# Will this change to a Trainium2 kernel pass its check?

The kernel runs 3 model parts in a row (beit, dsv2, gptneo) on the 8 cores of one Trainium2 chip. It is written with Tile and Bass and kept as a source tree under src/, which a build step joins into one file. The check builds it, runs it in the instruction-level simulator with the race detector on, and compares the outputs with a reference. The source before the change passes.

## The change

~~~diff
--- a/src/beit/finish.py
+++ b/src/beit/finish.py
@@ -32,11 +32,11 @@
         if p:
             latents.project(nc, arena, parts(t)[p - 1], d, s, p - 1)
             squares(nc, arena, c, t, s, p - 1)
-            warm(nc, arena, c, SUM[p - 1], 2)
+            warm(nc, arena, c, SUM[p - 1], 1)
+    squares(nc, arena, c, t, s, 3).then_inc(s.pe, 1)
     for last in latents.project(nc, arena, parts(t)[3], d, s, 3):
         last.then_inc(s.pe, 1)
-    squares(nc, arena, c, t, s, 3).then_inc(s.pe, 1)
-    nc.scalar.wait_ge(s.pe, 7)
+    nc.scalar.wait_ge(s.pe, 5)
     inv_root(nc, s, 0, t.rinv[:], arena.bank(6, 64), c.eps6[:], 1.0 / 1024)
     r = d.small[0:64, 0:1]
     inv_root(nc, s, 2, r, arena.bank(7, 1, rows=64), c.eps6[0:64, :], 1.0 / 1024)
--- a/src/beit/out_proj.py
+++ b/src/beit/out_proj.py
@@ -6,6 +6,7 @@
 from src.common.order import NUMBER
 from src.common.pe import accumulate, turn
 from src.common.sems import RING
+from src.common.warm import warm
 ALU = mybir.AluOpType
 ACT = mybir.ActivationFunctionType
 def spread(nc, arena, c, bank, row, stop=True):
@@ -54,6 +55,7 @@
     both, gap, var = arena.bank(2, 2), t.small[:, 0:1], t.small[:, 1:2]
     nc.tensor.wait_ge(s.dve, dve)
     nc.tensor.matmul(both, c.halves[:], t.aggr[:, 0, :], start=True, stop=True).then_inc(s.pe, 1)
+    warm(nc, arena, c, 6, 5)
     nc.vector.wait_ge(s.pe, pe + 1)
     nc.vector.tensor_tensor(gap, t.aggr[:, 0, 0:1], both[:, 0:1], ALU.subtract).then_inc(s.dve, 1)
     nc.vector.wait_ge(s.dve, dve + 1)
--- a/src/beit/stages.py
+++ b/src/beit/stages.py
@@ -47,7 +47,7 @@
         nc.sync.wait_ge(s.pe, 1)
         sp = k.load(done, "dsv2.wqr", "dsv2.wqr")
         sp = stream.own(nc, s, done, dsv2_loads.own_tiles(k.d, k.ins, k.on_sp), k.d.wkvo, sp)
-        k.load(done, "beit.wo", "dsv2.grow", sp)
+        k.load(done, "beit.wo", "dsv2.lift", sp)
         warm(nc, arena, c, 5, 12)
         at = norm_in.run(nc, arena, c, t, s)
         done.update({(s.dve, at[2] - 1): [c.cols_a[:]], (s.dve, at[2]): [c.cols_b[:]]})
@@ -69,7 +69,7 @@
             k.load(done, "beit.wup", "beit.wdn")
             warm(nc, arena, c, 6, 8)
             at = out_proj.project(nc, arena, c, t, s)
-            warm(nc, arena, c, 6, 8)
+            warm(nc, arena, c, 6, 12)
             at = out_proj.norm(nc, arena, c, t, s, at)
             done.update({(s.act, at[1] - 1): [t.hs0[:]], (s.dve, at[2] - 1): [t.hs1[:]], (s.act, at[1]): [t.hs2[:]], (s.dve, at[2]): [t.hs3[:]]})
             at = out_proj.turn_residual(nc, arena, c, t, s, at)
@@ -83,8 +83,8 @@
         done = {}
         with tc.tile_critical(name="beit_mlp", done=done):
             nc.sync.wait_ge(s.pe, 1)
-            k.load(done, "dsv2.lift", "dsv2.wg0")
-            warm(nc, arena, c, 6, 6)
+            k.load(done, "dsv2.wg0", "dsv2.wg0")
+            warm(nc, arena, c, 6, 1)
             at = mlp.up(nc, arena, c, t, s)
             done[(s.pe, at[0])] = [t.wup[:], *[x[:] for x in mlp.landing(t)]]
             at = mlp.down(nc, arena, t, s, at)
@@ -102,6 +102,8 @@
     done = {}
     with tc.tile_critical(name="beit_end", done=done):
         nc.scalar.preload_act_table_set("natural_log_exp_and_others")
+        nc.sync.wait_ge(s.pe, 1)
+        k.load(done, "dsv2.wg2", "dsv2.wo")
         at = finish.run(nc, arena, c, t, k.d, s)
         done.update({(s.dve, 2 * p + 1): [y[:]] for p, y in enumerate(finish.parts(t))})
         done[(s.act, 2)] = [t.rinv[:]]
--- a/src/common/order.py
+++ b/src/common/order.py
@@ -1,10 +1,10 @@
 ORDER = (
     "beit.x0", "beit.x1", "beit.x2", "beit.x3", "beit.wq", "beit.wk", "beit.wv", "beit.hank0", "beit.hank1",
-    "dsv2.wqr", "beit.wo", "beit.bor", "beit.lsr", "dsv2.cos", "dsv2.sin", "dsv2.grow",
+    "dsv2.wqr", "beit.wo", "beit.bor", "beit.lsr", "dsv2.cos", "dsv2.sin", "dsv2.grow", "dsv2.lift",
     "beit.wup", "beit.wdn",
-    "dsv2.lift", "dsv2.wg0",
-    "gptneo.k0", "gptneo.k1", "dsv2.wo", "dsv2.wu0",
-    "dsv2.wg2", "dsv2.wu2",
+    "dsv2.wg0",
+    "dsv2.wg2", "dsv2.wo",
+    "gptneo.k0", "gptneo.k1", "dsv2.wu0", "dsv2.wu2",
     "dsv2.wg1", "dsv2.wu1", "dsv2.sg1", "dsv2.su1", "dsv2.wd0", "dsv2.wd1", "dsv2.wd2", "dsv2.wd3",
     "gptneo.wq", "gptneo.wk", "gptneo.wv", "gptneo.v0", "gptneo.v1", "gptneo.wo",
 )
--- a/src/dsv2/stages.py
+++ b/src/dsv2/stages.py
@@ -14,7 +14,8 @@
     with tc.collective(replica_groups=EVERY, shared_outs=[x[:] for x in (t.lat, t.mix0, t.mix1)], sems=3) as cc:
         done = {}
         with tc.tile_critical(name="dsv2_entry", done=done):
-            warm(nc, arena, c, 4, 6)
+            nc.sync.wait_ge(s.pe, 3)
+            k.load(done, "gptneo.k0", "dsv2.wu2")
             at = latents.norm(nc, arena, c, t, s)
             query.piece(nc, arena, t, 0)
             query.piece(nc, arena, t, 1)
@@ -25,13 +26,11 @@
             done[(s.dve, at[2])] = [arena.banks[3][:]]
             at = query.last_piece(nc, arena, t, s, at)
             settle(done, s, at, [t.wqc, t.latn, t.ktmp, t.krot, t.kcs, t.small, t.hT, t.rall, t.rq, t.qn, t.qr, t.qtab,
-                                 c.eye, c.ones, c.ones32, c.cols_b, c.eps6, *[arena.banks[i] for i in (1, 2, 4, 7)]])
+                                 c.eye, c.ones32, c.cols_b, c.eps6, *[arena.banks[i] for i in (1, 2, 4, 7)]])
         gather(cc, 2, beit.flat(t.lat), t.lsrc[:].rearrange("p k c -> p (k c)"))
         beit.rows(k)
         done = {}
         with tc.tile_critical(name="dsv2_mix", done=done):
-            nc.sync.wait_ge(s.pe, 1)
-            k.load(done, "gptneo.k0", "dsv2.wu0")
             at = lift.run(nc, arena, c, t, s, k.on_dve)
             at, first = mix.run(nc, arena, c, t, s, at)
             done[(s.act, first)] = [t.mixs0[:]]
@@ -46,8 +45,6 @@
     with tc.collective(replica_groups=EVERY, shared_outs=[x[:] for x in (t.xg0, t.xg1, t.ssall)], sems=4) as cc:
         done = {}
         with tc.tile_critical(name="dsv2_out", done=done):
-            nc.sync.wait_ge(s.pe, 1)
-            k.load(done, "dsv2.wg2", "dsv2.wu2")
             warm(nc, arena, c, 3, 8)
             at = out_proj.run(nc, arena, c, t, s)
             done.update({(s.dve, 1): [t.xgs0[:]], (s.dve, 2): [t.xgs1[:]], (s.dve, 5): [t.xgs2[:]], (s.dve, 7): [t.x2T[:]]})
--- a/src/dsv2/weights.py
+++ b/src/dsv2/weights.py
@@ -53,7 +53,7 @@
     out = arena.bank16(7)
     nc.tensor.wait_ge(s.dve, 1)
     turn(nc, out, (t.cs[:, i, :] for i in range(3)), c.eye).then_inc(s.pe, 1)
-    warm(nc, arena, c, 6, 8)
+    warm(nc, arena, c, 6, 10)
     nc.vector.wait_ge(s.pe, 1)
     nc.vector.tensor_copy(t.gates[:, 0, :], gates)
     nc.vector.tensor_copy(t.gates[0:64, 1, :], gates[0:64, :])
~~~

## Review

The diff moves the square sums ahead of the last latent projection in src/beit/finish.py and lowers the scalar wait on s.pe from 7 to 5. This look reads that file to find which increments reach that count and which banks the projections, squares and warm calls use.

~~~text
$ cat -n src/beit/finish.py | sed -n '1,60p'
1	from concourse import mybir
2	from src.common.consts import first_column
3	from src.common.norms import inv_root
4	from src.common.pe import accumulate, empty
5	from src.common.warm import warm
6	from src.dsv2 import latents
7	ALU = mybir.AluOpType
8	SUM, ROWS = (1, 2, 4, 5), (6, 0, 5, 3)
9	def parts(t):
10	    return t.y0p0, t.y0p1, t.y0p2, t.y0p3
11	def piece(nc, arena, c, t, s, p):
12	    ls = first_column("beit_ls_m")
13	    y, part, ks = arena.bank(SUM[p], 128), (t.yall0, t.yall1, t.yall2, t.yall3)[p], slice(2 * p, 2 * p + 2)
14	    own = parts(t)[p]
15	    accumulate(nc, y, ((c.eye[:], part[:, r, :, :]) for r in range(8))).then_inc(s.pe, 1)
16	    nc.vector.wait_ge(s.pe, p + 1)
17	    for k in (2 * p, 2 * p + 1):
18	        last = nc.vector.scalar_tensor_tensor(own[:, k % 2, :], y[:, (k % 2) * 64:(k % 2 + 1) * 64], c.cols_a[:, ls + k:ls + k + 1],
19	                                              t.x1bT[:, k, :], ALU.mult, ALU.add)
20	    last.then_inc(s.dve, 1)
21	    nc.vector.wait_ge(s.dve, 2 * p + 1)
22	    nc.vector.tensor_tensor(t.sq[:, ks, :], own[:], own[:], ALU.mult).then_inc(s.dve, 1)
23	def squares(nc, arena, c, t, s, p):
24	    nc.tensor.wait_ge(s.dve, 2 * p + 2)
25	    for k in (2 * p, 2 * p + 1):
26	        row = nc.tensor.matmul(arena.bank(6, 64), c.ones[:], t.sq[:, k, :], start=k == 0, stop=k == 7)
27	        col = nc.tensor.matmul(arena.bank(7, 1, rows=64), t.sq[:, k, :], c.ones[:, 0:1], start=k == 0, stop=k == 7)
28	    return col
29	def run(nc, arena, c, t, d, s):
30	    for p in range(4):
31	        piece(nc, arena, c, t, s, p)
32	        if p:
33	            latents.project(nc, arena, parts(t)[p - 1], d, s, p - 1)
34	            squares(nc, arena, c, t, s, p - 1)
35	            warm(nc, arena, c, SUM[p - 1], 2)
36	    for last in latents.project(nc, arena, parts(t)[3], d, s, 3):
37	        last.then_inc(s.pe, 1)
38	    squares(nc, arena, c, t, s, 3).then_inc(s.pe, 1)
39	    nc.scalar.wait_ge(s.pe, 7)
40	    inv_root(nc, s, 0, t.rinv[:], arena.bank(6, 64), c.eps6[:], 1.0 / 1024)
41	    r = d.small[0:64, 0:1]
42	    inv_root(nc, s, 2, r, arena.bank(7, 1, rows=64), c.eps6[0:64, :], 1.0 / 1024)
43	    return 7, 4, 8, 0
44	def rows(nc, arena, c, t, pieces, s):
45	    for i, bank in enumerate(ROWS):
46	        tp = arena.bank16(bank)
47	        for k in range(8):
48	            for r in range(2):
49	                last = nc.tensor.transpose(tp[64 * r:64 * r + 64, k * 128:(k + 1) * 128], pieces[k // 2][:, 2 * i + r, k % 2, :], c.eye[:])
50	        last.then_inc(s.pe, 1)
51	        (nc.scalar if i == 1 else nc.vector).wait_ge(s.pe, i + 1)
52	        empty(nc, s, i == 1, row_tiles(t)[i][:], tp)
53	    return 4, 1, 3, 0
54	def row_tiles(t):
55	    return t.yrow0, t.yrow1, t.yrow2, t.yrow3
~~~

Lines 15 and 36-39 show four increments of s.pe from piece, then those of the projection and of squares; with squares moved first, its increment is the fifth. The return at line 43 still names 7. This look reads src/beit/stages.py, also in the diff: where do the moved loads and the semaphores of each critical block stand?

~~~text
$ cat -n src/beit/stages.py | sed -n '1,80p'
1	from src.beit import attention as mix
2	from src.beit import finish, loads, mlp, norm_in, out_proj, qkv
3	from src.common import consts, stream
4	from src.common.exchange import EVERY, gather, scatter
5	from src.common.sems import settle
6	from src.common.warm import warm
7	from src.dsv2 import loads as dsv2_loads
8	from src.dsv2 import start as dsv2
9	def flat(x):
10	    return x[:].rearrange("p r k c -> p r (k c)")
11	def start(k):
12	    nc, c, s, t, d = k.nc, k.c, k.s, k.b, k.d
13	    nc.scalar.preload_act_table_set("natural_log_exp_and_others")
14	    done = {}
15	    with k.tc.tile_critical(name="loads_in", done=done):
16	        consts.load_first(nc, c, s, k.ins)
17	        k.load(done, "beit.x0", "beit.hank1")
18	        consts.load_columns(nc, c, s, k.ins)
19	        k.on_sp = nc.sync.partition_id()
20	        nc.sync.nop().then_inc(s.sp, 1)
21	        nc.scalar.nop().then_inc(s.act, 1)
22	        done.update({(s.sp, 10): [c.rows_a[:], c.rows_b[:]], (s.act, 1): [c.first[:]]})
23	    with k.tc.tile_critical(name="pid_dve", done={(s.dve, 1): []}):
24	        k.on_dve = nc.vector.partition_id()
25	        nc.vector.nop().then_inc(s.dve, 1)
26	    consts.build(nc, c)
27	    done = {}
28	    with k.tc.tile_critical(name="own", done=done):
29	        out_proj.choose(nc, c, t, s, k.on_dve)
30	        done[(s.dve, 2)] = [t.sel[:], c.eye[:]]
31	def vectors(k):
32	    arena, c, s, t, done = k.arena, k.c, k.s, k.b, {}
33	    with k.tc.tile_critical(name="beit_vec", done=done):
34	        at = out_proj.vectors(k.nc, arena, c, t, s)
35	        settle(done, s, at, [t.lsa, t.lsr, t.bls, c.cols_a, c.ones, arena.banks[3]])
36	def own_rows(k):
37	    nc, s, t, done = k.nc, k.s, k.b, {}
38	    with k.tc.tile_critical(name="beit_own", done=done):
39	        out_proj.own_rows(nc, k.arena, t).then_inc(s.pe, 1)
40	        k.pid = nc.gpsimd.partition_id()
41	        nc.gpsimd.nop().then_inc(s.pool, 1)
42	        done.update({(s.pe, 1): [t.sel[:], t.x[:], k.arena.banks[5][:]], (s.pool, 1): []})
43	def attention(k):
44	    nc, tc, arena, c, s, t = k.nc, k.tc, k.arena, k.c, k.s, k.b
45	    done = {}
46	    with tc.tile_critical(name="beit_in", done=done):
47	        nc.sync.wait_ge(s.pe, 1)
48	        sp = k.load(done, "dsv2.wqr", "dsv2.wqr")
49	        sp = stream.own(nc, s, done, dsv2_loads.own_tiles(k.d, k.ins, k.on_sp), k.d.wkvo, sp)
50	        k.load(done, "beit.wo", "dsv2.grow", sp)
51	        warm(nc, arena, c, 5, 12)
52	        at = norm_in.run(nc, arena, c, t, s)
53	        done.update({(s.dve, at[2] - 1): [c.cols_a[:]], (s.dve, at[2]): [c.cols_b[:]]})
54	        at = qkv.run(nc, arena, c, t, s, at)
55	        at = mix.run(nc, arena, c, t, s, at)
56	        settle(done, s, at, [t.x, t.h, t.hT, t.stats, t.aggr, t.small, t.wq, t.wk, t.wv, t.qT, t.kT, t.v, t.p, t.pt, t.mixT, t.hank,
57	                             t.gb, c.eye, c.flip, c.ones, c.first, c.rows_a, c.rows_b, c.eps6, *arena.banks])
58	def feed_forward(k):
59	    nc, tc, arena, c, s, t = k.nc, k.tc, k.arena, k.c, k.s, k.b
60	    land = [t.mixr, *mlp.landing(t), t.yall0, t.yall1, t.yall2, t.yall3, k.d.hT, k.d.rall, k.d.wkv]
61	    with tc.collective(replica_groups=EVERY, shared_outs=[x[:] for x in land], sems=15) as cc:
62	        scatter(cc, 0, t.mixr[:], t.mixT[:], "R p (S c) -> S p R c")
63	        own_rows(k)
64	        vectors(k)
65	        dsv2.fold_query(k)
66	        done = {}
67	        with tc.tile_critical(name="beit_out", done=done):
68	            nc.sync.wait_ge(s.pe, 1)
69	            k.load(done, "beit.wup", "beit.wdn")
70	            warm(nc, arena, c, 6, 8)
71	            at = out_proj.project(nc, arena, c, t, s)
72	            warm(nc, arena, c, 6, 8)
73	            at = out_proj.norm(nc, arena, c, t, s, at)
74	            done.update({(s.act, at[1] - 1): [t.hs0[:]], (s.dve, at[2] - 1): [t.hs1[:]], (s.act, at[1]): [t.hs2[:]], (s.dve, at[2]): [t.hs3[:]]})
75	            at = out_proj.turn_residual(nc, arena, c, t, s, at)
76	            settle(done, s, at, [t.mixr, t.wo, t.lsa, t.bor, t.x1, t.stats, t.aggr, t.small, t.hn, t.x1bT, t.bls, c.eye, c.eye32, c.halves, c.ones,
77	                                 c.cols_a, c.eps6, *[arena.banks[i] for i in (0, 2, 3, 4, 5, 6, 7)]])
78	        for p, (dst, src) in enumerate(zip(mlp.landing(t), (t.hs0, t.hs1, t.hs2, t.hs3))):
79	            gather(cc, (1, 2, 13, 14)[p], flat(dst), src[:].rearrange("p k c -> p (k c)"), hold=p == 3)
80	        dsv2.tables(k)
~~~

Lines 46-50 and 67-69 show the loads behind sync waits on s.pe; beit_end was not reached in that output. This look reads the rest of src/beit/stages.py for it: which tiles does it settle, and does c.ones stay tracked there?

~~~text
$ cat -n src/beit/stages.py | sed -n '81,130p'
81	        dsv2.fold_own(k)
82	        gather(cc, 12, k.d.wkv[:], k.d.wkvs[:])
83	        done = {}
84	        with tc.tile_critical(name="beit_mlp", done=done):
85	            nc.sync.wait_ge(s.pe, 1)
86	            k.load(done, "dsv2.lift", "dsv2.wg0")
87	            warm(nc, arena, c, 6, 6)
88	            at = mlp.up(nc, arena, c, t, s)
89	            done[(s.pe, at[0])] = [t.wup[:], *[x[:] for x in mlp.landing(t)]]
90	            at = mlp.down(nc, arena, t, s, at)
91	            for p, y in enumerate((t.ysrc0, t.ysrc1, t.ysrc2, t.ysrc3)):
92	                done.setdefault((s.act, at[1] - 6 + 2 * p), []).append(y[:])
93	            settle(done, s, at, [t.wdn, t.hid, c.cols_a, c.ones, c.eye, *arena.banks])
94	        for p in range(4):
95	            scatter(cc, 3 + p, flat((t.yall0, t.yall1, t.yall2, t.yall3)[p]), flat((t.ysrc0, t.ysrc1, t.ysrc2, t.ysrc3)[p]))
96	        last_sums(k)
97	        for p, (dst, src) in enumerate(zip(dsv2.landing(k), finish.parts(t))):
98	            gather(cc, 7 + p, flat(dst), src[:].rearrange("p k c -> p (k c)"))
99	        gather(cc, 11, k.d.rall[:], t.rinv[0:1, :])
100	def last_sums(k):
101	    nc, tc, arena, c, s, t = k.nc, k.tc, k.arena, k.c, k.s, k.b
102	    done = {}
103	    with tc.tile_critical(name="beit_end", done=done):
104	        nc.scalar.preload_act_table_set("natural_log_exp_and_others")
105	        at = finish.run(nc, arena, c, t, k.d, s)
106	        done.update({(s.dve, 2 * p + 1): [y[:]] for p, y in enumerate(finish.parts(t))})
107	        done[(s.act, 2)] = [t.rinv[:]]
108	        settle(done, s, at, [t.yall0, t.yall1, t.yall2, t.yall3, t.x1bT, t.sq, k.d.wkv, k.d.small,
109	                             c.eye, c.ones, c.cols_a, c.eps6, *arena.banks])
110	def rows(k):
111	    arena, t, s, done, pieces = k.arena, k.b, k.s, {}, dsv2.landing(k)
112	    with k.tc.tile_critical(name="beit_rows", done=done):
113	        at = finish.rows(k.nc, arena, k.c, t, pieces, s)
114	        settle(done, s, at, [k.d.hT, *finish.row_tiles(t), k.c.eye, *[arena.banks[i] for i in finish.ROWS]])
115	def output(k):
116	    for i, rows in enumerate(finish.row_tiles(k.b)):
117	        k.out(k.outs[0][i * 128:(i + 1) * 128, :], rows[:])
~~~

The diff also gives dsv2_entry a sync wait for s.pe at 3 and drops c.ones from its settle list. This look reads the critical blocks in src/dsv2/stages.py: which calls increment s.pe there, and which tiles are settled?

~~~text
$ cat -n src/dsv2/stages.py | sed -n '1,65p'
1	from contextlib import contextmanager
2	from src.beit import stages as beit
3	from src.beit.finish import row_tiles as beit_rows
4	from src.common.counts import Counts, finish
5	from src.common.exchange import EVERY, credit, gather, hold, scatter
6	from src.common.sems import settle
7	from src.common.warm import warm
8	from src.dsv2 import attention as mix
9	from src.dsv2.config import HALVES
10	from src.dsv2 import down as out_sums, experts as hidden, finish as total, latents, lift, out_proj, query
11	from src.gptneo import stages as gptneo
12	def attention(k):
13	    nc, tc, arena, c, s, t = k.nc, k.tc, k.arena, k.c, k.s, k.d
14	    with tc.collective(replica_groups=EVERY, shared_outs=[x[:] for x in (t.lat, t.mix0, t.mix1)], sems=3) as cc:
15	        done = {}
16	        with tc.tile_critical(name="dsv2_entry", done=done):
17	            warm(nc, arena, c, 4, 6)
18	            at = latents.norm(nc, arena, c, t, s)
19	            query.piece(nc, arena, t, 0)
20	            query.piece(nc, arena, t, 1)
21	            at = latents.turn(nc, arena, c, t, s, at)
22	            done[(s.dve, at[2])] = [t.lsrc[:], arena.banks[0][:], arena.banks[5][:]]
23	            query.piece(nc, arena, t, 2)
24	            at = query.roots(nc, arena, c, t, s, at)
25	            done[(s.dve, at[2])] = [arena.banks[3][:]]
26	            at = query.last_piece(nc, arena, t, s, at)
27	            settle(done, s, at, [t.wqc, t.latn, t.ktmp, t.krot, t.kcs, t.small, t.hT, t.rall, t.rq, t.qn, t.qr, t.qtab,
28	                                 c.eye, c.ones, c.ones32, c.cols_b, c.eps6, *[arena.banks[i] for i in (1, 2, 4, 7)]])
29	        gather(cc, 2, beit.flat(t.lat), t.lsrc[:].rearrange("p k c -> p (k c)"))
30	        beit.rows(k)
31	        done = {}
32	        with tc.tile_critical(name="dsv2_mix", done=done):
33	            nc.sync.wait_ge(s.pe, 1)
34	            k.load(done, "gptneo.k0", "dsv2.wu0")
35	            at = lift.run(nc, arena, c, t, s, k.on_dve)
36	            at, first = mix.run(nc, arena, c, t, s, at)
37	            done[(s.act, first)] = [t.mixs0[:]]
38	            settle(done, s, at, [t.lat, t.latv, t.lift, t.kn, t.v, t.qn, t.qr, t.p, t.pt, t.small, t.mixs1, t.hT, t.resid, t.residg,
39	                                 c.eye, c.mask, c.cols_b, *arena.banks])
40	        for h, (dst, src) in enumerate(((t.mix0, t.mixs0), (t.mix1, t.mixs1))):
41	            gather(cc, h, dst[:], src[:])
42	        for h in range(2):
43	            gptneo.keys(k, h)
44	def experts(k):
45	    nc, tc, arena, c, s, t = k.nc, k.tc, k.arena, k.c, k.s, k.d
46	    with tc.collective(replica_groups=EVERY, shared_outs=[x[:] for x in (t.xg0, t.xg1, t.ssall)], sems=4) as cc:
47	        done = {}
48	        with tc.tile_critical(name="dsv2_out", done=done):
49	            nc.sync.wait_ge(s.pe, 1)
50	            k.load(done, "dsv2.wg2", "dsv2.wu2")
51	            warm(nc, arena, c, 3, 8)
52	            at = out_proj.run(nc, arena, c, t, s)
53	            done.update({(s.dve, 1): [t.xgs0[:]], (s.dve, 2): [t.xgs1[:]], (s.dve, 5): [t.xgs2[:]], (s.dve, 7): [t.x2T[:]]})
54	            settle(done, s, at, [t.wo, t.mix0, t.mix1, t.resid, t.residg, t.sq, t.ssrow, c.ones, c.eye, c.cols_b,
55	                                 *[arena.banks[i] for i in (0, 1, 2, 3, 4)]])
56	        for i, tokens in enumerate(HALVES):
57	            gather(cc, i, t.xg0[:, :, tokens], (t.xgs0, t.xgs1)[i][:])
58	        gather(cc, 2, t.xg1[:], t.xgs2[:])
59	        gather(cc, 3, t.ssall[:], t.ssrow[:], "R p c -> S (R p) c")
60	    done = {}
61	    with tc.tile_critical(name="dsv2_x2rows", done=done):
62	        at = total.residual_rows(nc, arena, c, t, s)
63	        settle(done, s, at, [t.x2T, t.x2n, c.eye32, arena.banks[5], arena.banks[6]])
64	    done = {}
65	    with tc.tile_critical(name="dsv2_up", done=done):
~~~

Line 108 and its settle list show c.ones tracked in beit_end, and dsv2_entry now starts loads from gptneo.k0 to dsv2.wu2. Open hazards: memory under the earlier loads, the s.pe counts, the sync queue, the use of c.ones in dsv2_entry. The tiles t.yall0 and t.x1bT of the settle list need an address. This look asks where src/beit/plan.py, likely their plan, places them.

~~~text
$ cat -n src/beit/plan.py | sed -n '1,75p'
1	from src.common.arena import BF16, F32
2	TABLE = {
3	    "beit.wq": ("early", 0, [128, 8, 128], BF16),
4	    "beit.wk": ("early", 2048, [128, 8, 128], BF16),
5	    "beit.wv": ("early", 4096, [128, 8, 128], BF16),
6	    "beit.wo": ("early", 6144, [128, 8, 1024], BF16),
7	    "beit.wup": ("early", 22528, [128, 8, 512], BF16),
8	    "beit.wdn": ("early", 30720, [128, 4, 1024], BF16),
9	    "beit.hank": ("early", 38912, [128, 2, 896], BF16),
10	    "beit.x": ("down", 0, [128, 4, 1024], BF16),
11	    "beit.h": ("down", 8192, [128, 4, 1024], BF16),
12	    "beit.hT": ("down", 16384, [128, 8, 512], BF16),
13	    "beit.qT": ("down", 24576, [128, 512], BF16),
14	    "beit.kT": ("down", 25600, [128, 512], BF16),
15	    "beit.v": ("down", 26624, [128, 4, 128], BF16),
16	    "beit.mixT": ("down", 27648, [128, 512], BF16),
17	    "beit.pt": ("down", 8192, [128, 2, 4, 512], BF16),
18	    "beit.p": ("act", 2048, [128, 3, 512], BF16),
19	    "beit.x1": ("down", 16384, [128, 512], F32),
20	    "beit.hn": ("down", 18432, [128, 512], BF16),
21	    "beit.lsa": ("up", 1024, [128, 512], BF16),
22	    "beit.bor": ("up", 2048, [1, 1024], BF16),
23	    "beit.lsr": ("up", 4096, [1, 1024], BF16),
24	    "beit.hs0": ("act", 8192, [128, 2, 64], BF16),
25	    "beit.hs1": ("act", 8448, [128, 2, 64], BF16),
26	    "beit.hs2": ("act", 8704, [128, 2, 64], BF16),
27	    "beit.hs3": ("act", 8960, [128, 2, 64], BF16),
28	    "beit.x1bT": ("act", 9216, [128, 8, 64], F32),
29	    "beit.hall0": ("up", 10240, [128, 8, 2, 64], BF16),
30	    "beit.hall1": ("up", 12288, [128, 8, 2, 64], BF16),
31	    "beit.hall2": ("up", 14336, [128, 8, 2, 64], BF16),
32	    "beit.hall3": ("up", 16384, [128, 8, 2, 64], BF16),
33	    "beit.yall0": ("up", 18432, [128, 8, 2, 64], BF16),
34	    "beit.yall1": ("up", 20480, [128, 8, 2, 64], BF16),
35	    "beit.yall2": ("up", 22528, [128, 8, 2, 64], BF16),
36	    "beit.yall3": ("up", 24576, [128, 8, 2, 64], BF16),
37	    "beit.mixr": ("up", 26624, [128, 8, 64], BF16),
38	    "beit.ysrc0": ("down", 8192, [128, 8, 2, 64], BF16),
39	    "beit.ysrc1": ("down", 10240, [128, 8, 2, 64], BF16),
40	    "beit.ysrc2": ("down", 12288, [128, 8, 2, 64], BF16),
41	    "beit.ysrc3": ("down", 14336, [128, 8, 2, 64], BF16),
42	    "beit.hid": ("down", 24576, [128, 4, 512], BF16),
43	    "beit.y0p0": ("act", 8192, [128, 2, 64], BF16),
44	    "beit.y0p1": ("act", 8448, [128, 2, 64], BF16),
45	    "beit.y0p2": ("act", 8704, [128, 2, 64], BF16),
46	    "beit.y0p3": ("act", 8960, [128, 2, 64], BF16),
47	    "beit.yrow0": ("act", 8448, [128, 1024], BF16),
48	    "beit.yrow1": ("act", 10496, [128, 1024], BF16),
49	    "beit.yrow2": ("raw", 27648, [128, 1024], BF16),
50	    "beit.yrow3": ("const", 7296, [128, 1024], BF16),
51	    "beit.sq": ("act", 6656, [128, 8, 64], BF16),
52	    "beit.rinv": ("act", 7680, [128, 64], F32),
53	    "beit.sel": ("act", 7168, [128, 4, 64], BF16),
54	    "beit.stats": ("act", 13312, [128, 4, 2, 6], F32),
55	    "beit.aggr": ("act", 13504, [128, 4, 2], F32),
56	    "beit.small": ("act", 13568, [128, 64], F32),
57	    "beit.gb": ("act", 13856, [128, 2, 8], F32),
58	    "beit.bls": ("act", 13824, [128, 8], F32),
59	}
~~~

The stages lines list wo, lift, lat, latn and x1bT as live in different blocks but give no address for any of them. This look reads src/dsv2/plan.py, likely the plan beside those stages: at which offsets do wg2, wo, wu0, wu2 and lift lie, and which tiles share their bytes?

~~~text
$ cat -n src/dsv2/plan.py | sed -n '1,75p'
1	from src.common.arena import BF16, F32
2	TABLE = {
3	    "dsv2.wqr": ("raw", 0, [128, 16, 384], BF16),
4	    "dsv2.wkv": ("raw", 12288, [128, 8, 576], BF16),
5	    "dsv2.wkvo": ("raw", 21504, [128, 2, 576], BF16),
6	    "dsv2.wkvs": ("raw", 23808, [128, 576], BF16),
7	    "dsv2.wqc": ("attn", 0, [128, 8, 512], BF16),
8	    "dsv2.lift": ("attn", 17408, [128, 4, 512], BF16),
9	    "dsv2.wo": ("attn", 21504, [128, 16, 256], BF16),
10	    "dsv2.wg": ("gate", 0, [128, 16, 880], BF16),
11	    "dsv2.wu": ("up", 0, [128, 16, 880], BF16),
12	    "dsv2.wd": ("down", 0, [128, 7, 2048], BF16),
13	    "dsv2.half": ("act", 2048, [128, 3, 384], F32),
14	    "dsv2.halfo": ("act", 2048, [128, 576], F32),
15	    "dsv2.gown": ("const", 9984, [128, 2], F32),
16	    "dsv2.qtab": ("const", 3200, [128, 384], F32),
17	    "dsv2.cs": ("const", 4736, [128, 3, 128], BF16),
18	    "dsv2.kcs": ("const", 5504, [64, 128], BF16),
19	    "dsv2.cst": ("const", 7296, [128, 2, 96], BF16),
20	    "dsv2.tab": ("const", 7680, [128, 384], BF16),
21	    "dsv2.town": ("const", 8448, [128, 64], BF16),
22	    "dsv2.grow": ("const", 8960, [1, 384], BF16),
23	    "dsv2.gates": ("const", 5760, [128, 2, 384], BF16),
24	    "dsv2.lsrc": ("const", 7296, [128, 5, 64], BF16),
25	    "dsv2.latn": ("const", 7936, [64, 512], BF16),
26	    "dsv2.krot": ("const", 8960, [64, 2, 64], BF16),
27	    "dsv2.ktmp": ("const", 9216, [64, 2, 64], F32),
28	    "dsv2.small": ("const", 9728, [128, 64], F32),
29	    "dsv2.hT": ("attn", 8192, [128, 4, 8, 2, 64], BF16),
30	    "dsv2.rall": ("act", 0, [1, 8, 64], F32),
31	    "dsv2.rq": ("act", 2048, [128, 384], F32),
32	    "dsv2.lat": ("early", 8192, [128, 8, 5, 64], BF16),
33	    "dsv2.mix0": ("early", 13312, [128, 8, 384], BF16),
34	    "dsv2.mix1": ("early", 19456, [128, 8, 384], BF16),
35	    "dsv2.resid": ("early", 25600, [128, 6, 2, 64], BF16),
36	    "dsv2.qn": ("early", 27648, [128, 2, 384], BF16),
37	    "dsv2.qr": ("early", 29184, [128, 2, 384], BF16),
38	    "dsv2.kn": ("early", 30720, [128, 2, 384], BF16),
39	    "dsv2.v": ("early", 32256, [128, 3, 256], BF16),
40	    "dsv2.pt": ("early", 33792, [128, 2, 3, 384], BF16),
41	    "dsv2.p": ("early", 38400, [128, 3, 384], BF16),
42	    "dsv2.latv": ("act", 2048, [128, 4, 384], BF16),
43	    "dsv2.mixs0": ("act", 5120, [128, 384], BF16),
44	    "dsv2.mixs1": ("act", 5888, [128, 384], BF16),
45	    "dsv2.x2T": ("raw", 24576, [128, 2, 384], F32),
46	    "dsv2.residg": ("act", 6656, [128, 2, 384], BF16),
47	    "dsv2.xgs0": ("early", 35328, [128, 192], BF16),
48	    "dsv2.xgs1": ("early", 35712, [128, 192], BF16),
49	    "dsv2.xgs2": ("early", 36096, [128, 384], BF16),
50	    "dsv2.sq": ("early", 36864, [128, 2, 384], BF16),
51	    "dsv2.ssrow": ("early", 38400, [1, 384], F32),
52	    "dsv2.x2n": ("act", 5376, [128, 3, 256], F32),
53	    "dsv2.xg0": ("early", 0, [128, 8, 384], BF16),
54	    "dsv2.xg1": ("early", 6144, [128, 8, 384], BF16),
55	    "dsv2.ssall": ("early", 40960, [8, 384], F32),
56	    "dsv2.rst": ("early", 27648, [128, 384], F32),
57	    "dsv2.rstg": ("early", 29184, [128, 2, 384], F32),
58	    "dsv2.t1": ("early", 32256, [128, 2, 384], F32),
59	    "dsv2.t2": ("early", 35328, [128, 2, 384], F32),
60	    "dsv2.sil": ("early", 38400, [128, 2, 384], BF16),
61	    "dsv2.hid": ("act", 0, [128, 7, 384], BF16),
62	    "dsv2.ysrc0": ("early", 13312, [128, 2048], BF16),
63	    "dsv2.ysrc1": ("early", 17408, [128, 2048], BF16),
64	    "dsv2.ysrc2": ("early", 21504, [128, 2048], BF16),
65	    "dsv2.yall0": ("gate", 0, [128, 8, 256], BF16),
66	    "dsv2.yall1": ("gate", 4096, [128, 8, 256], BF16),
67	    "dsv2.y16all": ("gate", 12288, [128, 8, 256], BF16),
68	    "dsv2.y1all0": ("up", 0, [128, 8, 256], BF16),
69	    "dsv2.y1all1": ("up", 4096, [128, 8, 256], BF16),
70	    "dsv2.y1all2": ("up", 8192, [128, 8, 256], BF16),
71	    "dsv2.four": ("up", 12288, [128, 4, 256], F32),
72	    "dsv2.y16s": ("gate", 22016, [128, 16, 16], BF16),
73	    "dsv2.y1n0": ("gate", 25088, [128, 256], BF16),
74	    "dsv2.y1n1": ("gate", 25600, [128, 256], BF16),
75	    "dsv2.y1n2": ("gate", 26112, [128, 256], BF16),
~~~

src/dsv2/plan.py places lift, wo and hT at 17408, 21504 and 8192 of attn, wg in gate and wu in up; src/beit/plan.py puts yall0-3 and mixr in up at 18432 to 27648. Open: which regions overlap, and how k.load finds and orders these tiles. This look asks where the region names and the order of the loads are defined.

~~~text
$ grep -rnE '"(attn|gate|up|early|down)"[,:]|def (load|alloc|own|warm|settle|project|norm|turn)\b|NUMBER|RING\b|"gptneo\.k[01]?"|nc\.sync\.wait_ge' src/common
src/common/warm.py:1:def warm(nc, arena, c, bank, n):
src/common/arena.py:7:    "gate": (10752, 28160),
src/common/arena.py:8:    "up": (38912, 28160),
src/common/arena.py:9:    "down": (67072, 28672),
src/common/arena.py:10:    "attn": (95744, 29696),
src/common/arena.py:12:    "early": (156160, 42496),
src/common/stream.py:1:from src.common.order import NUMBER, ORDER
src/common/stream.py:2:from src.common.sems import RING
src/common/stream.py:4:    numbers = range(NUMBER[first], NUMBER[last] + 1)
src/common/stream.py:7:        if n >= RING:
src/common/stream.py:8:            nc.sync.wait_ge(s.ring[n % RING], 16 * (n // RING))
src/common/stream.py:9:        nc.sync.dma_start(dst, src).then_inc(s.ring[n % RING], 16)
src/common/stream.py:13:def own(nc, s, done, pairs, tensor, at):
src/common/order.py:6:    "gptneo.k0", "gptneo.k1", "dsv2.wo", "dsv2.wu0",
src/common/order.py:11:NUMBER = {name: n for n, name in enumerate(ORDER)}
src/common/sems.py:1:RING = 24
src/common/sems.py:8:        self.ring = [tc.alloc_semaphore(f"ring{i}") for i in range(RING)]
src/common/sems.py:9:def settle(done, s, at, tensors):
src/common/pe.py:6:def turn(nc, out, blocks, eye):
~~~

The stages lines left open whether c.ones is read in dsv2_entry. This look searches src/dsv2 for uses of c.ones and calls of warm: does any of the calls in dsv2_entry read c.ones?

~~~text
$ grep -rnE 'c\.ones\b|warm\(' src/dsv2
src/dsv2/stages.py:17:            warm(nc, arena, c, 4, 6)
src/dsv2/stages.py:28:                                 c.eye, c.ones, c.ones32, c.cols_b, c.eps6, *[arena.banks[i] for i in (1, 2, 4, 7)]])
src/dsv2/stages.py:51:            warm(nc, arena, c, 3, 8)
src/dsv2/stages.py:54:            settle(done, s, at, [t.wo, t.mix0, t.mix1, t.resid, t.residg, t.sq, t.ssrow, c.ones, c.eye, c.cols_b,
src/dsv2/stages.py:68:        warm(nc, arena, c, 7, 8)
src/dsv2/stages.py:70:        settle(done, s, at, [t.xg0, t.xg1, t.wg, t.wu, t.ssall, t.rst, t.rstg, t.gates, t.t1, t.t2, t.sil, t.hid, c.ones, c.eye, c.ones32,
src/dsv2/start.py:17:        settle(done, s, at, [t.cs, t.cst, t.kcs, t.tab, t.town, t.grow, t.gates, t.qtab, k.c.eye, k.c.ones,
src/dsv2/weights.py:46:    nc.tensor.matmul(gates, c.ones[0:1, :], t.grow[:], start=True, stop=True).then_inc(s.pe, 1)
src/dsv2/weights.py:47:    warm(nc, arena, c, 6, 3)
src/dsv2/weights.py:56:    warm(nc, arena, c, 6, 8)
src/dsv2/out_proj.py:45:        warm(nc, arena, c, 3, 3)
src/dsv2/out_proj.py:47:        nc.tensor.matmul(ss, c.ones[:], t.sq[:, m, :], start=m == 0, stop=m == 1).then_inc(s.pe, 1)
~~~

Lines 7-12 of src/common/arena.py give gate, up, down, attn and early disjoint byte ranges; src/common/stream.py:4-9 picks ring n modulo 24 by the order. The grep in src/dsv2 shows c.ones in dsv2_entry from its warm at line 17 and its settle list. This look asks: which tiles of src share attn or gate, where is gptneo.k0, and who reads the ring?

~~~text
$ grep -rnE '\("(attn|gate)", |"(gptneo\.[kv][01]?|gptneo\.k[a-z]*)"|s\.ring|"dsv2\.(wo|lift|w[gu][02])"|def (place|free|alloc|tile)|"(raw|act|const)": \(' src
src/main.py:5:def tile_stack_beit_dsv2_gptneo_kernel(tc, ins, outs):
src/gptneo/plan.py:3:    "gptneo.kp": ("raw", 0, [128, 2, 16, 128], BF16),
src/gptneo/plan.py:6:    "gptneo.wk": ("attn", 0, [128, 16, 256], BF16),
src/gptneo/plan.py:7:    "gptneo.wv": ("attn", 8192, [128, 16, 256], BF16),
src/gptneo/plan.py:8:    "gptneo.wo": ("attn", 16384, [128, 2, 2048], BF16),
src/gptneo/plan.py:9:    "gptneo.oall": ("gate", 16384, [128, 8, 256], BF16),
src/gptneo/plan.py:29:    "gptneo.kn": ("up", 27552, [128, 32], F32),
src/gptneo/attention.py:28:    for load in (NUMBER["gptneo.v0"], NUMBER["gptneo.v1"]):
src/gptneo/attention.py:29:        nc.tensor.wait_ge(s.ring[load % RING], 16 * (load // RING + 1))
src/gptneo/weights.py:7:    nc.tensor.wait_ge(s.ring[load % RING], 16 * (load // RING + 1))
src/gptneo/out_proj.py:12:    nc.tensor.wait_ge(s.ring[load % RING], 16 * (load // RING + 1))
src/gptneo/loads.py:1:def tiles(ap):
src/gptneo/qkv.py:10:    nc.tensor.wait_ge(s.ring[load % RING], 16 * (load // RING + 1))
src/common/arena.py:6:    "const": (0, 10752),
src/common/arena.py:11:    "raw": (125440, 30720),
src/common/arena.py:13:    "act": (198656, 13984),
src/common/arena.py:22:    def place(self, name, region, at, shape, dtype=BF16):
src/common/stream.py:8:            nc.sync.wait_ge(s.ring[n % RING], 16 * (n // RING))
src/common/stream.py:9:        nc.sync.dma_start(dst, src).then_inc(s.ring[n % RING], 16)
src/common/order.py:5:    "dsv2.lift", "dsv2.wg0",
src/common/order.py:6:    "gptneo.k0", "gptneo.k1", "dsv2.wo", "dsv2.wu0",
src/common/order.py:7:    "dsv2.wg2", "dsv2.wu2",
src/common/order.py:9:    "gptneo.wq", "gptneo.wk", "gptneo.wv", "gptneo.v0", "gptneo.v1", "gptneo.wo",
src/beit/stages.py:86:            k.load(done, "dsv2.lift", "dsv2.wg0")
src/beit/norm_in.py:14:    nc.vector.wait_ge(s.ring[load % RING], 16 * (load // RING + 1))
src/beit/norm_in.py:24:        nc.scalar.wait_ge(s.ring[load % RING], 16 * (load // RING + 1))
src/beit/mlp.py:13:    nc.tensor.wait_ge(s.ring[load % RING], 16 * (load // RING + 1))
src/beit/mlp.py:33:    nc.tensor.wait_ge(s.ring[load % RING], 16 * (load // RING + 1))
src/beit/attention.py:13:        nc.tensor.wait_ge(s.ring[n % RING], 16 * (n // RING + 1))
src/beit/out_proj.py:26:        nc.tensor.wait_ge(s.ring[load % RING], 16 * (load // RING + 1))
src/beit/out_proj.py:34:    nc.tensor.wait_ge(s.ring[load % RING], 16 * (load // RING + 1))
src/beit/loads.py:3:def tiles(ap):
src/beit/qkv.py:14:        nc.tensor.wait_ge(s.ring[n % RING], 16 * (n // RING + 1))
src/beit/qkv.py:33:        nc.tensor.wait_ge(s.ring[load % RING], 16 * (load // RING + 1))
src/dsv2/stages.py:34:            k.load(done, "gptneo.k0", "dsv2.wu0")
src/dsv2/stages.py:50:            k.load(done, "dsv2.wg2", "dsv2.wu2")
src/dsv2/down.py:12:        nc.tensor.wait_ge(s.ring[load % RING], 16 * (load // RING + 1))
src/dsv2/experts.py:12:        nc.tensor.wait_ge(s.ring[load % RING], 16 * (load // RING + 1))
src/dsv2/plan.py:7:    "dsv2.wqc": ("attn", 0, [128, 8, 512], BF16),
src/dsv2/plan.py:8:    "dsv2.lift": ("attn", 17408, [128, 4, 512], BF16),
(60 lines in all)
~~~

The stages lines do not show which instructions raise s.pe in dsv2_entry, where the sync engine now waits for 3. This look searches src/dsv2/latents.py, one of the modules that block calls: how many increments of s.pe come, after which waits, and in what order?

~~~text
$ grep -rnE '^def |s\.pe|wait_ge|arena\.bank|return|yield' src/dsv2/latents.py
6:def project(nc, arena, y0, t, s, p):
7:    nc.tensor.wait_ge(s.dve, 2 * p + 1)
9:    for out, cols in ((arena.bank(0, rows=64), slice(0, 512)), (arena.bank(3, 64, rows=64), slice(512, 576))):
13:    return last
14:def norm(nc, arena, c, t, s):
15:    lat, rot = arena.bank(0, rows=64), arena.bank(3, 64, rows=64)
19:    nc.scalar.wait_ge(s.act, 2)
24:    nc.vector.wait_ge(s.dve, 1)
28:    nc.vector.wait_ge(s.act, 4)
30:    nc.vector.wait_ge(s.dve, 3)
32:    return 0, 4, 4, 0
33:def turn(nc, arena, c, t, s, at):
36:    tp = arena.bank16(5)
37:    nc.tensor.wait_ge(s.dve, dve)
40:    nc.tensor.transpose(tp[:, 256:320], t.krot[:, :, :].rearrange("p d c -> p (d c)"), c.eye[0:64, 0:64]).then_inc(s.pe, 1)
41:    nc.vector.wait_ge(s.pe, pe + 1)
45:    return pe + 1, act, dve + 1, pool
~~~

The PE counts of dsv2_entry also come from the query functions named at src/dsv2/stages.py:19-26. This look asks in src/dsv2/query.py: does piece or roots raise s.pe, and does any of those calls read the tiles that the moved loads now write?

~~~text
$ grep -rnE . src/dsv2/query.py
1:from concourse import mybir
2:from src.dsv2 import config
3:ALU = mybir.AluOpType
4:BANKS = (4, 1, 2, 7)
5:def piece(nc, arena, t, p, outputs=range(4)):
6:    h = t.hT[:, p, :, :, :]
7:    for n in outputs:
8:        for k in range(2):
9:            mm = nc.tensor.matmul(arena.bank(BANKS[n], 384), t.wqc[:, 2 * p + k, n * 128:(n + 1) * 128], h[:, 2:8, k, :],
10:                                  start=p == 0 and k == 0, stop=p == 3 and k == 1)
11:    return mm
12:def roots(nc, arena, c, t, s, at):
13:    pe, act, dve, pool = at
14:    row = arena.bank(3, 384)
15:    nc.tensor.wait_ge(s.dve, dve)
16:    nc.tensor.matmul(row, c.ones32[0:1, :], t.rall[0:1, 2:8, :], start=True, stop=True).then_inc(s.pe, 1)
17:    nc.vector.wait_ge(s.pe, pe + 1)
18:    nc.vector.tensor_scalar(t.rq[:], row, config.SCALE, None, ALU.mult)
19:    nc.vector.tensor_tensor(t.qtab[:], row, t.qtab[:], ALU.mult).then_inc(s.dve, 1)
20:    return pe + 1, act, dve + 1, pool
21:def last_piece(nc, arena, t, s, at):
22:    pe, act, dve, pool = at
23:    nc.vector.wait_ge(s.dve, dve)
24:    for n in range(4):
25:        piece(nc, arena, t, 3, (n,)).then_inc(s.pe, 1)
26:        nc.vector.wait_ge(s.pe, pe + n + 1)
27:        dst, table = ((t.qr, t.qtab) if n % 2 else (t.qn, t.rq))
28:        nc.vector.tensor_tensor(dst[:, n // 2, :], arena.bank(BANKS[n], 384), table[:], ALU.mult).then_inc(s.dve, 1)
29:    return pe + 4, act, dve + 4, pool
~~~

src/dsv2/latents.py:40 and src/dsv2/query.py:16,25 show increments 1, 2 and 3 to 6 of s.pe, so the threshold of 3 is met. No line read in src/dsv2/query.py names the tiles kp, wu, wg or wo. Still open from the diff is warm on bank 6 inside norm of src/beit/out_proj.py: does anything there hold bank 6 while warm writes it?

~~~text
$ cat -n src/beit/out_proj.py | sed -n '20,92p'
20	    for n in range(2):
21	        mm = accumulate(nc, arena.banks[5][64 * n:64 * n + 64, :], ((t.sel[:, i, :], t.x[:, i, n * 512:(n + 1) * 512]) for i in range(4)))
22	    return mm
23	def vectors(nc, arena, c, t, s):
24	    bd, ls = first_column("beit_b_down"), first_column("beit_ls_m")
25	    for load in (NUMBER["beit.bor"], NUMBER["beit.lsr"]):
26	        nc.tensor.wait_ge(s.ring[load % RING], 16 * (load // RING + 1))
27	    spread(nc, arena, c, 3, t.lsr).then_inc(s.pe, 1)
28	    nc.vector.tensor_tensor(t.bls[:], c.cols_a[:, bd:bd + 8], c.cols_a[:, ls:ls + 8], ALU.mult).then_inc(s.dve, 1)
29	    nc.scalar.wait_ge(s.pe, 1)
30	    nc.scalar.copy(t.lsa[:], arena.bank(3)).then_inc(s.act, 1)
31	    return 1, 1, 1, 0
32	def project(nc, arena, c, t, s):
33	    load = NUMBER["beit.wo"]
34	    nc.tensor.wait_ge(s.ring[load % RING], 16 * (load // RING + 1))
35	    spread(nc, arena, c, 4, t.bor, stop=False)
36	    for k in range(8):
37	        for n in range(2):
38	            mm = nc.tensor.matmul(arena.banks[4][64 * n:64 * n + 64, :], t.mixr[:, k, :], t.wo[:, k, n * 512:(n + 1) * 512],
39	                                  start=False, stop=k == 7)
40	        if k in (0, 7):
41	            mm.then_inc(s.pe, 1)
42	    nc.vector.wait_ge(s.pe, 2)
43	    nc.vector.tensor_tensor(t.x1[:], arena.bank(4), t.lsa[:], ALU.mult).then_inc(s.dve, 1)
44	    nc.vector.wait_ge(s.dve, 1)
45	    nc.vector.tensor_tensor(t.x1[:], t.x1[:], arena.bank(5), ALU.add).then_inc(s.dve, 1)
46	    nc.vector.wait_ge(s.dve, 2)
47	    nc.vector.bn_stats(t.stats[:, 0, 0, :], t.x1[:]).then_inc(s.dve, 1)
48	    nc.vector.wait_ge(s.dve, 3)
49	    nc.vector.bn_aggr(t.aggr[:, 0, :], t.stats[:, 0, 0, :]).then_inc(s.dve, 1)
50	    return 2, 0, 4, 0
51	def norm(nc, arena, c, t, s, at):
52	    pe, act, dve, pool = at
53	    g, b = first_column("beit_g_m"), first_column("beit_b_m")
54	    both, gap, var = arena.bank(2, 2), t.small[:, 0:1], t.small[:, 1:2]
55	    nc.tensor.wait_ge(s.dve, dve)
56	    nc.tensor.matmul(both, c.halves[:], t.aggr[:, 0, :], start=True, stop=True).then_inc(s.pe, 1)
57	    nc.vector.wait_ge(s.pe, pe + 1)
58	    nc.vector.tensor_tensor(gap, t.aggr[:, 0, 0:1], both[:, 0:1], ALU.subtract).then_inc(s.dve, 1)
59	    nc.vector.wait_ge(s.dve, dve + 1)
60	    nc.vector.scalar_tensor_tensor(var, gap, gap, both[:, 1:2], ALU.mult, ALU.add).then_inc(s.dve, 1)
61	    nc.scalar.wait_ge(s.dve, dve + 2)
62	    inv_root(nc, s, act, var, var, c.eps6[:])
63	    nc.vector.wait_ge(s.act, act + 2)
64	    nc.vector.tensor_scalar(t.hn[:], t.x1[:], both[:, 0:1], var, ALU.subtract, ALU.mult).then_inc(s.dve, 1)
65	    nc.tensor.wait_ge(s.dve, dve + 3)
66	    for p in range(2):
67	        turn(nc, arena.bank16((7, 3)[p]), (t.hn[:, k * 128:(k + 1) * 128] for k in (2 * p, 2 * p + 1)), c.eye).then_inc(s.pe, 1)
68	    for p, hs in enumerate((t.hs0, t.hs1, t.hs2, t.hs3)):
69	        tp, on_dve = arena.bank16((7, 3)[p % 2]), p % 2
70	        (nc.scalar, nc.vector)[on_dve].wait_ge(s.pe, pe + 2 + on_dve)
71	        for i, j in enumerate(TILES[p]):
72	            n, k = j // 4, j % 4
73	            src = tp[:, k % 2 * 128 + n * 64:k % 2 * 128 + n * 64 + 64]
74	            gain, bias = c.cols_a[:, g + j:g + j + 1], c.cols_a[:, b + j:b + j + 1]
75	            if on_dve:
76	                last = nc.vector.tensor_scalar(hs[:, i, :], src, gain, bias, ALU.mult, ALU.add)
77	            else:
78	                last = nc.scalar.activation(hs[:, i, :], src, ACT.Identity, bias=bias, scale=gain)
79	        last.then_inc((s.act, s.dve)[on_dve], 1)
80	    return pe + 3, act + 4, dve + 5, pool
81	def turn_residual(nc, arena, c, t, s, at):
82	    pe, act, dve, pool = at
83	    xt = arena.bank(0)
84	    turn(nc, xt, (t.x1[:, k * 128:(k + 1) * 128] for k in range(4)), c.eye32).then_inc(s.pe, 1)
85	    nc.vector.wait_ge(s.pe, pe + 1)
86	    nc.vector.tensor_tensor(t.x1bT[:].rearrange("p (n k) t -> p k n t", n=2), xt.rearrange("p (k n t) -> p k n t", k=4, n=2),
87	                            t.bls[:].rearrange("p (n k) -> p k n", n=2).unsqueeze(3).broadcast_to([128, 4, 2, 64]), ALU.add).then_inc(s.dve, 1)
88	    return pe + 1, act, dve + 1, pool
~~~

Lines 51-79 of src/beit/out_proj.py use banks 2, 7 and 3, so warm on bank 6 meets no reader in norm. Left open: the release of gate and attn bytes, since 60 matching lines were cut at 40, the Tile entry rule and the clearing of s.pe. Does the changed kernel pass the whole check?

## Verdict

1. The change issues lift, wg2 with wo, and k0 to wu2 earlier, reorders squares and the last projection, and resizes warm calls.
2. Counts in beit_end: src/beit/finish.py:15 gives four increments of s.pe. The old wait for 7 covered squares behind the projection; squares is now the fifth, and the projection gives the sixth and seventh. The wait for 5 covers banks 6 and 7, while the projection uses banks 0 and 3 (src/dsv2/latents.py:9). The return of 7 still holds.
3. Memory: src/common/arena.py:7-10 separates gate, up, down and attn. yall0-3 lie in up at 18432-26624 (src/beit/plan.py:33-36), under wu, but beit_end loads only wg2 and wo; wu0 and wu2 come in dsv2_entry, after beit_end settles yall. In attn, hT ends at 16384, lift spans 17408-21504 and wo 21504-29696. kp ends at 8192 in raw, below wkv at 12288. Other occupants of gate and attn were not compared here.
4. Sync wait for 3 in dsv2_entry: src/dsv2/latents.py:40, src/dsv2/query.py:16 and 25 reach it without the new loads.
5. Ring: src/common/stream.py:8-9 follows NUMBER; wu0 is 24 and wu2 is 25, each behind a wait for 16. The ranges follow ORDER without a gap.
6. warm: bank 6 is free in norm. c.ones has no other reader found in dsv2_entry.
7. Weightiest: tile release and clearing of s.pe, open but likely ordered by Tile. The outcome is likely a pass.

Forecast: passes.

## The check

~~~text
tile_stack_beit_dsv2_gptneo.py: 47 modules, 1798 lines
Relative error of output 0 in the simulator: 3.510e-03
Relative error of output 1 in the simulator: 5.922e-03
Relative error of output 2 in the simulator: 6.524e-03
1 passed
~~~

## What the pass rests on

The check passed, with relative errors of 3.510e-03, 5.922e-03 and 6.524e-03. The lines read make the fifth s.pe increment the one that tells the scalar engine that the sums in banks 6 and 7 are complete. Without it, does the race detector report the read of bank 6 or 7?

In src/beit/finish.py the scalar engine waits for s.pe at 5 before inv_root reads bank 6 and then bank 7. The four increments from piece come first; the fifth comes with the last matmul of squares for part 3, which completes both sums. With the wait at 4, the scalar engine may read bank 6 after the fourth accumulation in piece, while the tensor engine has yet to add squares of parts 2 and 3. Nothing else read orders that read after those matmuls, so a data race should be reported.

~~~diff
--- a/src/beit/finish.py
+++ b/src/beit/finish.py
@@ -36,7 +36,7 @@
     squares(nc, arena, c, t, s, 3).then_inc(s.pe, 1)
     for last in latents.project(nc, arena, parts(t)[3], d, s, 3):
         last.then_inc(s.pe, 1)
-    nc.scalar.wait_ge(s.pe, 5)
+    nc.scalar.wait_ge(s.pe, 4)
     inv_root(nc, s, 0, t.rinv[:], arena.bank(6, 64), c.eps6[:], 1.0 / 1024)
     r = d.small[0:64, 0:1]
     inv_root(nc, s, 2, r, arena.bank(7, 1, rows=64), c.eps6[0:64, :], 1.0 / 1024)
~~~

The build should succeed and the simulated run should fail with a data race between a tensor matmul into PSUM bank 6 from squares and the scalar read in inv_root; no deadlock is expected.

~~~text
tile_stack_beit_dsv2_gptneo.py: 47 modules, 1798 lines
E   concourse.bass_interp.WorkerFailure: Worker process crashed during simulation: 1 (exit code 1), 2 (exit code 1), 3 (exit code 1), 4 (exit code 1), 5 (exit code 1), 6 (exit code 1), 8 (exit code 1)
E   Worker 1 raised RuntimeError: Attempt to read from psum tensor bank6 but that data is in the middle of an accumulation group.
E   caused by RuntimeError: in instruction I-1247: OpDebugInfo(OpDebugInfoData { op_name: None, tensorizer_id: None, filename: Some("tile_stack_beit_dsv2_gptneo.py"), lineno: Some(140), bass_funcname: Some("common_norms__inv_root"), kernel_name: Some("test_tile_stack_beit_dsv2_gptneo:timed_kernel"), 
E   (The other workers' errors are in this exception's `raised`, and on stderr.)
1 failed
~~~

## Why

In src/beit/finish.py the changed kernel issues squares for part 3 before the last projection. Its increment of s.pe is the fifth, after the four from piece, and the scalar engine waits for 5 before inv_root reads bank 6. With that wait at 4, squares for parts 2 and 3 could still be outstanding; Worker 1's read of bank6 in inv_root fell in the middle of an accumulation group. This bears out the wait; the runs do not isolate the moved loads or the warm calls.

The forecast of the try slipped in naming a data race: the message was a RuntimeError about an unfinished accumulation group.

Both passing versions let inv_root read bank 6 after the increment from squares for part 3, the seventh before and the fifth now; a wait for 4 failed.

Read before the verdict: src/beit/finish.py:1-60, src/beit/stages.py:1-80, src/beit/stages.py:81-130, src/dsv2/stages.py:1-65, src/beit/plan.py:1-75, src/dsv2/plan.py:1-75, src/beit/out_proj.py:20-92.
